# Will this change to a Trainium2 kernel pass its check?

The kernel runs 3 model parts in a row (eva02, sana, gemma270) on the 8 cores of one Trainium2 chip. It is written with Tile and Bass and kept as a source tree under src/, which a build step joins into one file. The check builds it, runs it in the instruction-level simulator with the race detector on, and compares the outputs with a reference. The source before the change passes.

## The change

~~~diff
--- a/src/eva02/own_norm.py
+++ b/src/eva02/own_norm.py
@@ -48,21 +48,22 @@
         s.hold(s.act, a, t[f"a{i}"], ar.pairs[i // 2])
     expand(env, s, t)
     statistics(0)
+    statistics(1)
     ready = c.cast(s)
-    env.vec_n.transpose(s, c.ident, ready, 7)
-    biases(env, s, t)
-    statistics(1)
-    gains(env, s, t, 0, 3)
+    s.pe.wait(s.dve, ready)
     turn(0)
     statistics(2)
-    gains(env, s, t, 3, 5)
     turn(1)
     statistics(3)
-    gains(env, s, t, 5, 8)
+    env.vec_n.transpose(s, c.ident, ready, 7)
+    gains(env, s, t, 0, 2)
+    turn(2)
+    gains(env, s, t, 2, 4)
+    turn(3)
+    gains(env, s, t, 4, 8)
+    biases(env, s, t)
     table(env, s, t, 0)
-    turn(2)
     table(env, s, t, 1)
-    turn(3)
     nc.scalar.preload_act_table_set("natural_log_exp_and_others")
     spin(nc, s, ar, 6, c.ident, t["expand"][:, 0, 0:512], 3, [])
     s.uses(t["x4"], t["xh"], t["x_own"], t["w_gain"], t["bias"], env.rows.tile, t["angles"], t["expand"], t["trig"], ar.pairs[3], ar.pairs[2])
@@ -97,6 +98,6 @@
     s.pe.wait(s.pool, env.expanded)
     for k in range(8):
         v = nc.tensor.transpose(ar.bank16(4 + i)[:, k * 128:k * 128 + 128], t["expand"][:, i, k * 128:k * 128 + 128], c.ident)
-    s.act.wait(s.pe, s.pe.sig(v))
-    s.act.sig(nc.scalar.copy(t["trig"][:, i], ar.bank16(4 + i)))
+    s.dve.wait(s.pe, s.pe.sig(v))
+    s.dve.sig(nc.vector.tensor_copy(t["trig"][:, i], ar.bank16(4 + i)))
 
~~~

## Review

The diff reorders calls in src/eva02/own_norm.py and moves the trig copy from the scalar engine to the vector engine. Which waits, banks and tiles do statistics, turn, gains, biases, table and spin use in this file, and which lines order them?

~~~text
$ cat -n src/eva02/own_norm.py | sed -n '1,80p'
1	import concourse.bass as bass
2	from src.common.norm import RowNorm
3	from src.common.ops import ADD
4	from src.common.warm import spin
5	def loads(env, s, t, g):
6	    nc, c = env.nc, env.consts
7	    x = lambda q, i: q.dma_start(out=t["x4"][:, i], in_=g("x")[i * 128:i * 128 + 128, :]).then_inc(env.sem(f"x{i}"), 16)
8	    nc.scalar.preload_act_table_set("abs_reciprocal_sqrt_and_small")
9	    x(nc.sync, 0)
10	    c.load(nc.scalar)
11	    x(nc.scalar, 1)
12	    env.vec_n.load(s, nc.scalar, False)
13	    env.stream.pump(s, 1)
14	    x(nc.scalar, 2)
15	    odd = nc.gpsimd.partition_id() % 2
16	    for half in range(2):
17	        first = odd * 512 if half == 0 else 512 - odd * 512
18	        for i, n in enumerate(("cos", "sin")):
19	            src = g(n)[bass.ds(first, 512), :].rearrange("(t p) c -> p t c", p=128)
20	            nc.gpsimd.dma_start(out=t["angles"][:, i, half * 4:half * 4 + 4], in_=src).then_inc(env.sem("angles"), 16)
21	    x(nc.sync, 3)
22	    pid = nc.sync.partition_id()
23	    nc.sync.dma_start(out=t["x_own"][:], in_=g("x")[bass.ds(pid // 2 * 128, 128), :]).then_inc(env.sem("x_own"), 16)
24	    env.vec_a.load(s, nc.sync, True)
25	    env.rows.load(nc.sync)
26	    env.vec_b.load(s, nc.sync, True)
27	def run(env, s, t, g):
28	    nc, ar, c = env.nc, env.arena, env.consts
29	    loads(env, s, t, g)
30	    c.start(s)
31	    norms, xh_read = {}, {}
32	    def statistics(i):
33	        norms[i] = RowNorm(env, s, ("e_a", "e_a2")[i % 2], 1e-6)
34	        s.dve.wait_dma(env.sem(f"x{i}"), 16)
35	        for h in range(2):
36	            norms[i].chunk(t["x4"][:, i, h * 512:h * 512 + 512])
37	        norms[i].finish()
38	    def turn(i):
39	        xh = t["xh"][:, i % 2]
40	        if i > 1:
41	            s.dve.wait(s.pe, xh_read[i - 2])
42	        s.pe.wait(*norms[i].apply(xh, t["x4"][:, i]))
43	        for k in range(8):
44	            v = nc.tensor.transpose(ar.bank16(i)[:, k * 128:k * 128 + 128], xh[:, k * 128:k * 128 + 128], c.ident)
45	        xh_read[i] = s.pe.sig(v)
46	        s.act.wait(s.pe, xh_read[i])
47	        a = s.act.sig(nc.scalar.copy(t[f"a{i}"][:].rearrange("p k c -> p (k c)"), ar.bank16(i)))
48	        s.hold(s.act, a, t[f"a{i}"], ar.pairs[i // 2])
49	    expand(env, s, t)
50	    statistics(0)
51	    ready = c.cast(s)
52	    env.vec_n.transpose(s, c.ident, ready, 7)
53	    biases(env, s, t)
54	    statistics(1)
55	    gains(env, s, t, 0, 3)
56	    turn(0)
57	    statistics(2)
58	    gains(env, s, t, 3, 5)
59	    turn(1)
60	    statistics(3)
61	    gains(env, s, t, 5, 8)
62	    table(env, s, t, 0)
63	    turn(2)
64	    table(env, s, t, 1)
65	    turn(3)
66	    nc.scalar.preload_act_table_set("natural_log_exp_and_others")
67	    spin(nc, s, ar, 6, c.ident, t["expand"][:, 0, 0:512], 3, [])
68	    s.uses(t["x4"], t["xh"], t["x_own"], t["w_gain"], t["bias"], env.rows.tile, t["angles"], t["expand"], t["trig"], ar.pairs[3], ar.pairs[2])
69	def biases(env, s, t):
70	    nc, ar, v, w = env.nc, env.arena, env.vec_n, env.stream.peek(0)
71	    s.dve.wait(s.dve, v.ready)
72	    b16 = s.dve.sig(nc.vector.tensor_copy(t["bias16"][:], v.cols[:, 8:16]))
73	    s.pe.wait_dma(*env.stream.landed(0))
74	    s.pe.wait(s.dve, b16)
75	    for i in range(3):
76	        for k in range(8):
77	            x = nc.tensor.matmul(ar.bank(6)[:, i:i + 1], w[:, i, k, :], t["bias16"][:, k:k + 1], start=k == 0, stop=k == 7)
78	    p = s.pe.sig(x)
79	    s.dve.wait(s.pe, p)
80	    s.dve.sig(nc.vector.tensor_tensor(out=t["bias"][:], in0=ar.bank(6)[:, 0:3], in1=v.cols[:, 16:19], op=ADD))
~~~

Those lines showed bank 6 written by biases at line 77 and handed to spin at line 67, with turn on bank16(i) and a vec_n transpose given 7. What do gains, expand and table at the end of the file write and wait on, and who guards the trig copy in the last hunk?

~~~text
$ cat -n src/eva02/own_norm.py | sed -n '80,130p'
80	    s.dve.sig(nc.vector.tensor_tensor(out=t["bias"][:], in0=ar.bank(6)[:, 0:3], in1=v.cols[:, 16:19], op=ADD))
81	    s.uses(t["bias16"], env.stream.slot(0))
82	def gains(env, s, t, k0, k1):
83	    nc, v, w = env.nc, env.vec_n, env.stream.peek(0)
84	    s.act.wait_dma(*env.stream.landed(0))
85	    s.act.wait(s.dve, v.ready)
86	    for k in range(k0, k1):
87	        s.act.sig(nc.scalar.mul(t["w_gain"][:, :, k, :], w[:, :, k, :], v.cols[:, k:k + 1]))
88	def expand(env, s, t):
89	    nc = env.nc
90	    s.pool.wait_dma(env.sem("angles"), 64)
91	    ex = t["expand"][:].rearrange("p i (t h j two) -> p i t h j two", t=8, h=2, j=32)
92	    for i in range(2):
93	        for h in range(2):
94	            env.expanded = s.pool.sig(nc.gpsimd.tensor_copy(ex[:, i, :, h], t["angles"][:, i].unsqueeze(3).to_broadcast([128, 8, 32, 2])))
95	def table(env, s, t, i):
96	    nc, ar, c = env.nc, env.arena, env.consts
97	    s.pe.wait(s.pool, env.expanded)
98	    for k in range(8):
99	        v = nc.tensor.transpose(ar.bank16(4 + i)[:, k * 128:k * 128 + 128], t["expand"][:, i, k * 128:k * 128 + 128], c.ident)
100	    s.act.wait(s.pe, s.pe.sig(v))
101	    s.act.sig(nc.scalar.copy(t["trig"][:, i], ar.bank16(4 + i)))
~~~

Those lines showed that table makes the tensor engine wait only on the pool signal, and that line 80 reads bank 6 on the vector engine. From line 67, spin gets ar, 6 and an empty list: which addresses does spin write, and does it wait for anything?

~~~text
$ cat -n src/common/warm.py | sed -n '1,40p'
1	def spin(nc, s, arena, bank, lhsT, rhs, n, ready):
2	    for w in ready:
3	        s.pe.wait(*w)
4	    width = rhs.shape[-1]
5	    for _ in range(n):
6	        v = nc.tensor.matmul(arena.bank(bank)[:, 0:width], lhsT, rhs, start=True, stop=True)
7	    return s.pe.sig(v)
~~~

Line 6 writes arena.bank(bank) from column 0, and the empty list at line 67 gives no wait, so hazard A is spin overwriting bank 6 before line 80 reads it. Hazard B is bank 7 of the transpose, hazard C is v.ready. First, how do bank, bank16 and pairs in the arena named at line 1 map to PSUM?

~~~text
$ cat -n src/common/arena.py | sed -n '1,60p'
1	from concourse import mybir
2	F32, BF16 = mybir.dt.float32, mybir.dt.bfloat16
3	SLOT, SLOTS = 7168, 14
4	SIZES = {"consts": 5952, "rows": 5120, "cache": 34816, "land": 19200, "work": 47296, "ring": SLOTS * SLOT}
5	REGIONS, TOTAL = {}, 0
6	for _name, _size in SIZES.items():
7	    REGIONS[_name] = (TOTAL, _size)
8	    TOTAL += _size
9	class Arena:
10	    def __init__(self, nc, ctx):
11	        self.nc, self.base = nc, -(-nc.sbuf_base // 64) * 64
12	        ctx.enter_context(nc.sbuf_tensor("arena", [128, TOTAL + 64], mybir.dt.uint8))
13	        self.pairs = [ctx.enter_context(nc.psum_tensor(f"pair{i}", [128, 1024], F32)) for i in range(4)]
14	    def place(self, name, shape, dtype, region, at):
15	        size = mybir.dt.size(dtype)
16	        for n in shape[1:]:
17	            size *= n
18	        start, length = REGIONS[region]
19	        assert at % 32 == 0 and at + size <= length, (name, region, at, size, length)
20	        return self.nc.alloc_sbuf_tensor_at(name, shape, dtype, offset=self.base + start + at)
21	    def place_all(self, plan):
22	        return {n: self.place(n, *p) for n, p in plan.items()}
23	    def bank(self, i):
24	        return self.pairs[i // 2][:, i % 2 * 512:i % 2 * 512 + 512]
25	    def bank16(self, i):
26	        return self.bank(i).bitcast(BF16)
~~~

Line 24 puts bank 6 in pairs[3] columns 0 to 511, so spin covers the three columns of line 80, and bank 7 is the other half. The arena adds no wait. Where are transpose, cast, start, wait, sig, uses, hold, RowNorm and spin defined and called?

~~~text
$ grep -rnE 'def (transpose|cast|start|wait|sig|uses|hold|apply|finish|chunk|wait_dma|peek|landed|pump)\b|class (RowNorm|Sync|Stream)|spin\(|Norm\(|OwnNorm|own_norm' src
src/sana/mlp.py:7:    norm = RowNorm(env, s, "s_m", 1e-5)
src/sana/mlp.py:18:    spin(nc, s, ar, 0, env.consts.ident, t["mixT"][:].rearrange("p a b -> p (a b)")[:, 0:512], 4, [])
src/sana/enter.py:8:    norm = RowNorm(env, s, "s_a", 1e-5)
src/sana/attend.py:34:    spin(nc, s, ar, 4, c.ident, t["hT_s"][:].rearrange("p a b -> p (a b)")[:, 0:512], 6, [])
src/sana/attend.py:51:    spin(nc, s, ar, 4, env.consts.ident, t["hT_s"][:].rearrange("p a b -> p (a b)")[:, 0:512], 6, free)
src/common/rowbias.py:12:    def wait(self, s):
src/common/norm.py:5:class RowNorm:
src/common/norm.py:10:    def chunk(self, src, *ready):
src/common/norm.py:18:    def finish(self):
src/common/norm.py:24:    def apply(self, out, src):
src/common/warm.py:1:def spin(nc, s, arena, bank, lhsT, rhs, n, ready):
src/common/stream.py:5:class Stream:
src/common/stream.py:32:    def pump(self, s, upto=None, after=None):
src/common/stream.py:50:    def peek(self, n):
src/common/stream.py:52:    def landed(self, n):
src/common/lanes.py:5:    def sig(self, inst):
src/common/lanes.py:9:    def wait(self, other, n):
src/common/lanes.py:13:    def wait_dma(self, sem, n):
src/common/lanes.py:21:    def hold(self, lane, n, *tensors):
src/common/lanes.py:26:    def uses(self, *tensors):
src/common/consts.py:21:    def start(self, s):
src/common/consts.py:26:    def cast(self, s):
src/common/vectors.py:24:    def transpose(self, s, ident, ready, bank):
src/eva02/mixing.py:14:    def chunk(self, ch, out_pair, waits, between=None):
src/eva02/layer.py:1:from src.eva02 import attention, gate, hidden, mlp_in, own_norm
src/eva02/layer.py:6:        own_norm.run(env, s, t, g)
src/eva02/project.py:19:    def finish(self, u, ks=range(8)):
src/eva02/attention.py:8:    warm = lambda bank, n: spin(env.nc, s, env.arena, bank, env.consts.ident, t["raw"][:, K, 0:512], n, [])
src/eva02/hidden.py:34:    spin(nc, s, ar, 6, env.consts.ident, t["h2T"][:].rearrange("p a b -> p (a b)")[:, 0:512], 14, [])
src/eva02/hidden.py:38:    spin(nc, s, ar, 6, env.consts.ident, t["h2T"][:].rearrange("p a b -> p (a b)")[:, 0:512], 3, [])
src/eva02/own_norm.py:33:        norms[i] = RowNorm(env, s, ("e_a", "e_a2")[i % 2], 1e-6)
src/eva02/own_norm.py:67:    spin(nc, s, ar, 6, c.ident, t["expand"][:, 0, 0:512], 3, [])
src/eva02/mlp_in.py:14:    spin(nc, s, ar, 2, c.ident, t["x_own"][:, 0:512], 6, [])
src/eva02/mlp_in.py:17:    norm = RowNorm(env, s, "e_m", 1e-6)
src/eva02/mlp_in.py:28:    spin(nc, s, ar, 2, env.consts.ident, t["own"][:].rearrange("p a b -> p (a b)")[:, 0:512], 8, [])
~~~

The list put wait, sig, hold and uses in src/common/lanes.py and transpose in src/common/vectors.py. For hazard A: do lines of lanes.py make sig, hold or uses order anything for the tensor engine, or does wait alone do so?

~~~text
$ cat -n src/common/lanes.py | sed -n '1,50p'
1	from contextlib import contextmanager
2	class Lane:
3	    def __init__(self, eng, sem):
4	        self.eng, self.sem, self.n, self.seen = eng, sem, 0, {}
5	    def sig(self, inst):
6	        inst.then_inc(self.sem, 1)
7	        self.n += 1
8	        return self.n
9	    def wait(self, other, n):
10	        if n > self.seen.get(id(other), 0):
11	            self.seen[id(other)] = n
12	            self.eng.wait_ge(other.sem, n)
13	    def wait_dma(self, sem, n):
14	        self.eng.wait_ge(sem, n)
15	class Section:
16	    def __init__(self, nc, sems):
17	        self.pe, self.act, self.dve, self.pool = (
18	            Lane(e, s) for e, s in zip((nc.tensor, nc.scalar, nc.vector, nc.gpsimd), sems)
19	        )
20	        self.done, self.all, self.late, self.norm_read = {}, [], [], {}
21	    def hold(self, lane, n, *tensors):
22	        self.done.setdefault((lane.sem, n), []).extend(t[:] for t in tensors)
23	    def hold_all(self, waits, *tensors):
24	        for w in waits:
25	            self.hold(*w, *tensors)
26	    def uses(self, *tensors):
27	        self.all.extend(tensors)
28	    def close(self):
29	        for tensor, given in self.late:
30	            if not given():
31	                self.hold(self.pe, self.pe.n, tensor)
32	        lanes = [x for x in (self.pe, self.act, self.dve, self.pool) if x.n]
33	        for x in lanes:
34	            self.hold(x, x.n, *self.all)
35	        return self.done
36	class Lanes:
37	    def __init__(self, tc):
38	        self.tc = tc
39	        self.sets = [[tc.alloc_semaphore(f"{e}{i}") for e in ("pe", "act", "dve", "pool")] for i in range(2)]
40	        self.turn = 0
41	    @contextmanager
42	    def section(self, name):
43	        s = Section(self.tc.nc, self.sets[self.turn])
44	        self.turn ^= 1
45	        done = {}
46	        with self.tc.tile_critical(name=name, done=done):
47	            yield s
48	            done.update(s.close())
~~~

Transpose is defined at line 24 of src/common/vectors.py, as the list of definitions printed. For hazards B and C: which engine writes bank 7, which reads it and sets v.ready, and does the tensor engine wait there on the cast?

~~~text
$ cat -n src/common/vectors.py | sed -n '1,50p'
1	from src.common.ops import BF16, F32
2	class Vectors:
3	    def __init__(self, tc, arena, name, at, entries):
4	        self.nc, self.arena, self.entries, self.col, n = tc.nc, arena, entries, {}, 0
5	        for key, vec in entries:
6	            self.col[key] = n
7	            n += -(-vec.shape[0] // 128)
8	        self.n = n
9	        self.rows = arena.place(name + "_rows", [128, 128], BF16, "consts", at + 512)
10	        self.cols = arena.place(name + "_cols", [128, 128], F32, "consts", at)
11	        self.landed, self.total = tc.alloc_semaphore(name), 0
12	    def load(self, s, queue, clear):
13	        if clear:
14	            queue.wait_ge(s.dve.sem, s.dve.sig(self.nc.vector.memset(self.rows[:], 0.0)))
15	        s.uses(self.rows)
16	        for key, vec in self.entries:
17	            at, full = self.col[key], vec.shape[0] // 128
18	            if full:
19	                queue.dma_start(out=self.rows[at:at + full, :], in_=vec[0:full * 128].rearrange("(k p) -> k p", p=128)).then_inc(self.landed, 16)
20	                self.total += 16
21	            if vec.shape[0] % 128:
22	                queue.dma_start(out=self.rows[at + full:at + full + 1, 0:vec.shape[0] % 128], in_=vec[full * 128:].unsqueeze(0)).then_inc(self.landed, 16)
23	                self.total += 16
24	    def transpose(self, s, ident, ready, bank):
25	        s.pe.wait_dma(self.landed, self.total)
26	        s.pe.wait(s.dve, max(ready, s.dve.n))
27	        ps = self.arena.bank16(bank)[:, 0:self.n]
28	        n = s.pe.sig(self.nc.tensor.transpose(ps, self.rows[0:self.n, :], ident[0:self.n, 0:self.n]))
29	        s.dve.wait(s.pe, n)
30	        s.uses(self.rows, self.cols)
31	        self.ready = s.dve.sig(self.nc.vector.tensor_copy(self.cols[:, 0:self.n], ps))
32	        return self.ready
33	    def __call__(self, key, k=0):
34	        return self.cols[:, self.col[key] + k:self.col[key] + k + 1]
~~~

In lanes.py, wait (lines 9 to 12) and wait_dma (lines 13 and 14) make an engine wait. Bank 7 is written at vectors.py line 28 and read by the vector engine behind line 29, with v.ready set at line 31, so C stays ordered in gains and biases. Hazard D: does RowNorm's apply, in the moved turns, share tiles or wait on something the new order delays?

~~~text
$ cat -n src/common/norm.py | sed -n '1,50p'
1	from src.common.ops import F32, FN, MULT, SUB
2	def scratch(arena, name, at):
3	    p = lambda n, w, o: arena.place(f"{name}_{n}", [128, w], F32, "consts", at + o)
4	    return {"st": p("st", 36, 0), "mv": p("mv", 2, 160), "rs": p("rs", 1, 192)}
5	class RowNorm:
6	    def __init__(self, env, s, site, eps):
7	        self.site = site
8	        self.nc, self.s, self.m, self.eps, self.n = env.tc.nc, s, env.norms[site], env.consts.eps[eps], 0
9	        s.uses(*self.m.values(), env.consts.small)
10	    def chunk(self, src, *ready):
11	        i, self.n = self.n, self.n + 1
12	        for w in ready:
13	            self.s.dve.wait(*w)
14	        if i == 0 and self.s.norm_read.get(self.site):
15	            self.s.dve.wait(*self.s.norm_read[self.site])
16	        self.last = self.s.dve.sig(self.nc.vector.bn_stats(out=self.m["st"][:, 6 * i:6 * i + 6], in_=src))
17	        return self.last
18	    def finish(self):
19	        nc, s, m = self.nc, self.s, self.m
20	        s.dve.wait(s.dve, self.last)
21	        a = s.dve.sig(nc.vector.bn_aggr(out=m["mv"][:], in_=m["st"][:, 0:6 * self.n]))
22	        s.act.wait(s.dve, a)
23	        self.ready = s.act.sig(nc.scalar.activation(out=m["rs"][:], in_=m["mv"][:, 1:2], func=FN.Abs_reciprocal_sqrt, bias=self.eps, scale=1.0))
24	    def apply(self, out, src):
25	        s, m = self.s, self.m
26	        s.dve.wait(s.act, self.ready)
27	        s.norm_read[self.site] = (s.act, self.ready)
28	        return s.dve, s.dve.sig(self.nc.vector.tensor_scalar(out=out, in0=src, scalar1=m["mv"][:, 0:1], scalar2=m["rs"][:, 0:1], op0=SUB, op1=MULT))
~~~

The list of definitions put start and cast in src/common/consts.py at lines 21 and 26. For hazard E, the identity used by turn(0), which the diff now guards with its own wait on ready: which engine makes ident, and which signal does cast return?

~~~text
$ cat -n src/common/consts.py | sed -n '1,45p'
1	import numpy as np
2	from src.common.ops import BF16, F32
3	def tables():
4	    t = np.zeros((128, 2, 128), np.float32)
5	    t[:, 0, :] = np.eye(128)
6	    for i in range(0, 128, 2):
7	        t[i + 1, 1, i] = -1.0
8	        t[i, 1, i + 1] = 1.0
9	    return t
10	class Consts:
11	    def __init__(self, tc, arena):
12	        self.nc = tc.nc
13	        self.full = arena.place("tables_f", [128, 2, 128], F32, "consts", 0)
14	        self.half = arena.place("tables_b", [128, 3, 128], BF16, "consts", 1024)
15	        self.small = arena.place("small", [128, 8], F32, "consts", 1792)
16	        self.ident, self.rot, self.ones = (self.half[:, i, :] for i in range(3))
17	        self.eps = {1e-6: self.small[:, 0:1], 1e-5: self.small[:, 1:2]}
18	        self.landed = tc.alloc_semaphore("tables")
19	    def load(self, queue):
20	        queue.dma_start(out=self.full[:], in_=self.nc.inline_tensor(tables(), name="tables")[:, :, :]).then_inc(self.landed, 16)
21	    def start(self, s):
22	        nc = self.nc
23	        for v, ap in self.eps.items():
24	            nc.vector.memset(ap, v)
25	        nc.vector.memset(self.half[:, 2, :], 1.0)
26	    def cast(self, s):
27	        nc = self.nc
28	        s.dve.wait_dma(self.landed, 16)
29	        s.uses(self.full, self.half, self.small)
30	        return s.dve.sig(nc.vector.tensor_copy(self.half[:, 0:2, :], self.full[:]))
~~~

Cast returns a vector-engine signal at line 30, so the added pe wait on ready covers ident (E closed); RowNorm's lines 20, 22 and 26 keep D ordered, since statistics and turns keep their relative order. Hazard A stays open: would the detector report unsynchronised accesses whatever the simulated timing, and does it cover PSUM?

~~~text
$ grep -rnE '[Rr]ace.?[Dd]etect|data race|vector.?clock|happens.?before' lib/concourse
(library or docs, not printed)
~~~

Hazard A turns on when the detector reports an unordered pair, which the lines of the lanes file leave open. Do the pages in docs say whether semaphores alone order engines and whether PSUM overlaps count as a race?

~~~text
$ grep -rnE '[Rr]ace.?[Dd]etect|data race|races|happens.?before|tile_critical' docs
(library or docs, not printed)
~~~

Two greps pointed to lib/concourse/race_detector.pyi lines 75 to 241 and docs 02-tile.md line 118, which says that Tile puts no waits of its own between the instructions of a critical section's body, even on one engine. So hazard A rests on semaphores. Does the detector stub judge by per-engine clocks rather than simulated time, and does it track PSUM?

~~~text
$ cat -n lib/concourse/race_detector.pyi | sed -n '65,144p'
(library or docs, not printed)
~~~

Those lines of the stub did not show whether the detector tracks PSUM, so that stays likely. Hazards C, D and E are closed by waits that were read, and B is closed at bank 7 for the lines read. Hazard A, spin over the bias sums in bank 6, has no wait left. Does the check on the changed kernel report it as a data race?

## Verdict

1. The change moves the vec_n transpose, gains and biases behind the first turns, puts biases and both tables after turn(3), and gives the trig copy to the vector engine.
2. Bank 7 and v.ready: vectors.py lines 26 to 31 order the transpose and its copy; gains waits on v.ready at line 85 and biases at line 71, both traced later. Closed.
3. ident: consts.py line 30 returns a vector-engine signal, and the added pe wait on ready precedes turn(0). Closed.
4. Norm scratch: statistics and turns keep their relative order, with the waits at norm.py lines 20, 22 and 26. Closed.
5. Trig: the vector engine waits for the transposes' signal before its copy. Closed.
6. Bank 6: own_norm.py line 77 writes its columns 0 to 2, and the vector engine reads them at line 80. Spin at line 67 then writes columns 0 to 511 of that bank (warm.py line 6, arena.py line 24) with an empty wait list. Before, turn(2) and turn(3) stood between, and line 42 made the tensor engine wait for a vector signal later than line 80. Now the tables follow, and line 97 waits on pool alone. The last vector wait on the tensor engine is b16 at line 74, before line 80.
7. The page at 02-tile.md line 118 says that Tile puts no waits of its own between the instructions of a critical section's body, and lanes.py line 46 opens such a section. The read and the overwrite are unordered. PSUM tracking by the detector was not read, yet a data race is likely.

Forecast: data race.

## The check

~~~text
tile_stack_eva02_sana_gemma270.py: 42 modules, 1735 lines
E   concourse.bass_interp.WorkerRaceCondition: Worker process crashed during simulation: 1 (exit code 1), 2 (exit code 1), 3 (exit code 1), 4 (exit code 1), 5 (exit code 1), 6 (exit code 1), 7 (exit code 1), 8 (exit code 1)
E   Worker 1 raised bass_rust.PsumBankConflict: PSUM bank conflict (core 0): PE WRITE(pair3) and the earlier DVE READ(pair3) both use PSUM bank 6, partitions 0-31, and nothing orders them: the earlier instruction is DVE instruction #25 and engine PE is only synchronized with DVE instructions through #24. Two engines may not access one 2048-byte PSUM bank within the same 32-partition quadrant at the same time, reads included and whether or not their bytes overlap (here partitions 0-127 on DVE and 0-127 on PE): the bank is one single-ported RAM per partition and the hardware does not arbitrate. On trn2 the NEFF runs to completion and NRT reports TRAINIUM_NC_ERROR_TYPE_PSUM_COLLISION (NRT_EXEC_COMPLETED_WITH_ERR, code 1004), a colliding read can return corrupted data and a colliding Activation or DVE write is mostly dropped; measured for every pairing of a PE write, an Activation read or write and a DVE read or write in one block, clean across quadrants and across banks. Order the two with a semaphore wait, or put them on different banks. (neuron-cc's scheduler fences such pairs, in a p
E   Prior Instruction I-438 : DVE TensorTensor wait:S[pe0]>=6 out=[dt.float32@timed_kernel/bias_152_set:[[3, 128], [1, 3]]] in=[dt.float32@pair3_set:[[1024, 128], [1, 3]], dt.float32@timed_kernel/vec_n_cols_112_set+16:[[128, 128], [1, 3]]] op=AluOpType.add  update:S[dve0]++1 layer=timed_kernel
E   Current Instruction I-461 :  PE Matmult out=[dt.float32@pair3_set:[[1024, 128], [1, 512]]] in=[dt.bfloat16@timed_kernel/expand_140_set:[[2048, 128], [1, 512]], dt.bfloat16@timed_kernel/tables_b_109_set:[[384, 128], [1, 128]]] start_tensor_calc=True stop_tensor_calc=True tile_size=(128, 128) tile_position=(0, 0)  layer=timed_kernel
E   Prior READ AP: PhysicalAccessPattern(ap=[[1024, 128], [1, 3]], offset=0, dtype=dt.float32, dynamic_ap_info=None, memref='pair3', memsetref='pair3_set', shape_register=None, bass_ap=None)
E   Current WRITE AP: PhysicalAccessPattern(ap=[[1024, 128], [1, 512]], offset=0, dtype=dt.float32, dynamic_ap_info=None, memref='pair3', memsetref='pair3_set', shape_register=None, bass_ap=None)
E   Prior Instruction Traceback:
E     File "test_sim_stack_eva02_sana_gemma270.py", line 1161, in test_tile_stack_eva02_sana_gemma270
E       _rtest()
E     File "test_sim_stack_eva02_sana_gemma270.py", line 867, in test_tile_stack_eva02_sana_gemma270
E       _ret = tile_stack_eva02_sana_gemma270_kernel(tc, ins, outs)
E     File "src/main.py:17, in tile_stack_eva02_sana_gemma270_kernel
E       schedule__run(common_env__Env(tc, common_arena__Arena(tc.nc, ctx), ins), outs)
E     File "src/schedule.py:34, in schedule__run
E       sana_layer__enter_section(env, t, ex, eva02_layer__run(env, t, ex))
E     File "src/eva02/layer.py:6, in eva02_layer__run
E       eva02_own_norm__run(env, s, t, g)
E     File "src/eva02/own_norm.py:64, in eva02_own_norm__run
E       eva02_own_norm__biases(env, s, t)
E     File "src/eva02/own_norm.py:81, in eva02_own_norm__biases
E       s.dve.sig(nc.vector.tensor_tensor(out=t["bias"][:], in0=ar.bank(6)[:, 0:3], in1=v.cols[:, 16:19], op=common_ops__ADD))
E   Current Instruction Traceback:
E     File "test_sim_stack_eva02_sana_gemma270.py", line 1161, in test_tile_stack_eva02_sana_gemma270
E       _rtest()
E     File "test_sim_stack_eva02_sana_gemma270.py", line 867, in test_tile_stack_eva02_sana_gemma270
E       _ret = tile_stack_eva02_sana_gemma270_kernel(tc, ins, outs)
E     File "src/main.py:17, in tile_stack_eva02_sana_gemma270_kernel
E       schedule__run(common_env__Env(tc, common_arena__Arena(tc.nc, ctx), ins), outs)
E     File "src/schedule.py:34, in schedule__run
E       sana_layer__enter_section(env, t, ex, eva02_layer__run(env, t, ex))
E     File "src/eva02/layer.py:6, in eva02_layer__run
E       eva02_own_norm__run(env, s, t, g)
E     File "src/eva02/own_norm.py:68, in eva02_own_norm__run
E       common_warm__spin(nc, s, ar, 6, c.ident, t["expand"][:, 0, 0:512], 3, [])
E     File "src/common/warm.py:6, in common_warm__spin
E       v = nc.tensor.matmul(arena.bank(bank)[:, 0:width], lhsT, rhs, start=True, stop=True)
E   (The other workers' errors are in this exception's `raised`, and on stderr.)
1 failed
~~~

## Finding the cause

The check reported a PSUM bank conflict on bank 6: the matmul of spin against the bias tensor_tensor, DVE instruction 25, with the tensor engine synchronized through 24. So the detector does track PSUM. How do lines 49 to 82 of the changed file stand, and does anything between biases and spin make the tensor engine wait on the vector engine?

~~~text
$ cat -n src/eva02/own_norm.py | sed -n '49,103p'
49	    expand(env, s, t)
50	    statistics(0)
51	    statistics(1)
52	    ready = c.cast(s)
53	    s.pe.wait(s.dve, ready)
54	    turn(0)
55	    statistics(2)
56	    turn(1)
57	    statistics(3)
58	    env.vec_n.transpose(s, c.ident, ready, 7)
59	    gains(env, s, t, 0, 2)
60	    turn(2)
61	    gains(env, s, t, 2, 4)
62	    turn(3)
63	    gains(env, s, t, 4, 8)
64	    biases(env, s, t)
65	    table(env, s, t, 0)
66	    table(env, s, t, 1)
67	    nc.scalar.preload_act_table_set("natural_log_exp_and_others")
68	    spin(nc, s, ar, 6, c.ident, t["expand"][:, 0, 0:512], 3, [])
69	    s.uses(t["x4"], t["xh"], t["x_own"], t["w_gain"], t["bias"], env.rows.tile, t["angles"], t["expand"], t["trig"], ar.pairs[3], ar.pairs[2])
70	def biases(env, s, t):
71	    nc, ar, v, w = env.nc, env.arena, env.vec_n, env.stream.peek(0)
72	    s.dve.wait(s.dve, v.ready)
73	    b16 = s.dve.sig(nc.vector.tensor_copy(t["bias16"][:], v.cols[:, 8:16]))
74	    s.pe.wait_dma(*env.stream.landed(0))
75	    s.pe.wait(s.dve, b16)
76	    for i in range(3):
77	        for k in range(8):
78	            x = nc.tensor.matmul(ar.bank(6)[:, i:i + 1], w[:, i, k, :], t["bias16"][:, k:k + 1], start=k == 0, stop=k == 7)
79	    p = s.pe.sig(x)
80	    s.dve.wait(s.pe, p)
81	    s.dve.sig(nc.vector.tensor_tensor(out=t["bias"][:], in0=ar.bank(6)[:, 0:3], in1=v.cols[:, 16:19], op=ADD))
82	    s.uses(t["bias16"], env.stream.slot(0))
83	def gains(env, s, t, k0, k1):
84	    nc, v, w = env.nc, env.vec_n, env.stream.peek(0)
85	    s.act.wait_dma(*env.stream.landed(0))
86	    s.act.wait(s.dve, v.ready)
87	    for k in range(k0, k1):
88	        s.act.sig(nc.scalar.mul(t["w_gain"][:, :, k, :], w[:, :, k, :], v.cols[:, k:k + 1]))
89	def expand(env, s, t):
90	    nc = env.nc
91	    s.pool.wait_dma(env.sem("angles"), 64)
92	    ex = t["expand"][:].rearrange("p i (t h j two) -> p i t h j two", t=8, h=2, j=32)
93	    for i in range(2):
94	        for h in range(2):
95	            env.expanded = s.pool.sig(nc.gpsimd.tensor_copy(ex[:, i, :, h], t["angles"][:, i].unsqueeze(3).to_broadcast([128, 8, 32, 2])))
96	def table(env, s, t, i):
97	    nc, ar, c = env.nc, env.arena, env.consts
98	    s.pe.wait(s.pool, env.expanded)
99	    for k in range(8):
100	        v = nc.tensor.transpose(ar.bank16(4 + i)[:, k * 128:k * 128 + 128], t["expand"][:, i, k * 128:k * 128 + 128], c.ident)
101	    s.dve.wait(s.pe, s.pe.sig(v))
102	    s.dve.sig(nc.vector.tensor_copy(t["trig"][:, i], ar.bank16(4 + i)))
~~~

No vector wait stands on the tensor engine between biases and spin: both tables wait on pool at line 98, and the vector-engine waits go the other way at line 101. Does the check pass when spin waits for the signal of the bias sum at line 81?

The message names spin's matmul (warm.py line 6, called at own_norm.py line 68) writing bank 6 while the vector-engine tensor_tensor of line 81, DVE instruction 25, may still read its first three columns; the tensor engine is synchronized with the vector engine through 24 only. The last such wait is the one on b16 at line 75, ahead of the bias matmuls. Both tables wait on pool at line 98, and spin gets an empty list. Before the change, turn(2) and turn(3) came after biases, and line 42 there made the tensor engine wait for later vector signals. The moved call, now biases at line 64 behind turn(3), removed that order. Having spin wait for the signal of line 81 restores it and leaves the new order alone.

~~~diff
--- a/src/eva02/own_norm.py
+++ b/src/eva02/own_norm.py
@@ -61,11 +61,11 @@
     gains(env, s, t, 2, 4)
     turn(3)
     gains(env, s, t, 4, 8)
-    biases(env, s, t)
+    summed = biases(env, s, t)
     table(env, s, t, 0)
     table(env, s, t, 1)
     nc.scalar.preload_act_table_set("natural_log_exp_and_others")
-    spin(nc, s, ar, 6, c.ident, t["expand"][:, 0, 0:512], 3, [])
+    spin(nc, s, ar, 6, c.ident, t["expand"][:, 0, 0:512], 3, [(s.dve, summed)])
     s.uses(t["x4"], t["xh"], t["x_own"], t["w_gain"], t["bias"], env.rows.tile, t["angles"], t["expand"], t["trig"], ar.pairs[3], ar.pairs[2])
 def biases(env, s, t):
     nc, ar, v, w = env.nc, env.arena, env.vec_n, env.stream.peek(0)
@@ -78,8 +78,9 @@
             x = nc.tensor.matmul(ar.bank(6)[:, i:i + 1], w[:, i, k, :], t["bias16"][:, k:k + 1], start=k == 0, stop=k == 7)
     p = s.pe.sig(x)
     s.dve.wait(s.pe, p)
-    s.dve.sig(nc.vector.tensor_tensor(out=t["bias"][:], in0=ar.bank(6)[:, 0:3], in1=v.cols[:, 16:19], op=ADD))
+    summed = s.dve.sig(nc.vector.tensor_tensor(out=t["bias"][:], in0=ar.bank(6)[:, 0:3], in1=v.cols[:, 16:19], op=ADD))
     s.uses(t["bias16"], env.stream.slot(0))
+    return summed
 def gains(env, s, t, k0, k1):
     nc, v, w = env.nc, env.vec_n, env.stream.peek(0)
     s.act.wait_dma(*env.stream.landed(0))
~~~

The bank 6 conflict is gone, since spin's first matmul waits for the bias sum. The remaining moves were found ordered by waits that were read, so the check likely passes with values matching the reference.

~~~text
tile_stack_eva02_sana_gemma270.py: 42 modules, 1736 lines
Relative error of output 0 in the simulator: 4.780e-03
Relative error of output 1 in the simulator: 4.270e-03
Relative error of output 2 in the simulator: 5.753e-03
1 passed
~~~

The fix was run again with one part left out at a time (lines of the changed kernel):
- src/eva02/own_norm.py:64: needed; without it: E   NameError: name 'summed' is not defined
- src/eva02/own_norm.py:68: needed; without it: E   concourse.bass_interp.WorkerRaceCondition: Worker process crashed during simulation: 1 (exit code 1), 2 (exit code 1), 3 (exit code 1), 4 (exit code 1), 5 (exit code 1), 6 (exit code 1), 7 (exit c
- src/eva02/own_norm.py:81: needed; without it: E   NameError: name 'summed' is not defined
- src/eva02/own_norm.py:83: needed; without it: E   TypeError: '>' not supported between instances of 'NoneType' and 'int'

## Why

In src/eva02/own_norm.py, biases has the vector engine read PSUM bank 6 for the bias sum; spin, with an empty wait list, later has the tensor engine overwrite that bank. In the old order all four turns followed biases, and line 42 made the tensor engine wait for vector signals later than the sum. The change put biases behind turn(3), and the two tables after it name only the pool signal for the tensor engine. The check reported a PsumBankConflict: the sum was DVE instruction 25, PE was synchronized through 24. With spin waiting for the sum's signal the check passed; without that wait a WorkerRaceCondition returned. Here spin's overwrite held where the tensor engine had waited for the sum's signal or a later vector signal, and failed where its last vector wait was for an earlier one.

Read before the verdict: src/eva02/own_norm.py:1-80, src/eva02/own_norm.py:80-130, src/common/warm.py:1-40, src/common/arena.py:1-60, src/common/lanes.py:1-50, src/common/vectors.py:1-50, src/common/norm.py:1-50, src/common/consts.py:1-45, lib/concourse/race_detector.pyi:65-144.
